# Will this change to a Trainium2 kernel pass its check?

The kernel runs 3 model parts in a row (swinl, vae, smol135) on the 8 cores of one Trainium2 chip. It is written with Tile and Bass and kept as a source tree under src/, which a build step joins into one file. The check builds it, runs it in the instruction-level simulator with the race detector on, and compares the outputs with a reference. The source before the change passes.

## The change

~~~diff
--- a/src/common/consts.py
+++ b/src/common/consts.py
@@ -1,6 +1,6 @@
 from src.common.dt import ALU, BF
 from src.common.stream import landed, ring
-EARLY = [("swinl_g_a", 6), ("swinl_b_a", 6), ("swinl_b_q", 3), ("swinl_b_k", 3)]
+EARLY = [("swinl_b_q", 3), ("swinl_b_k", 3)]
 LATE = [
     ("swinl_g_m", 6), ("swinl_b_m", 6), ("swinl_b_up", 24), ("vae_g_r1", 4), ("vae_b_r1", 4),
     ("vae_g_r2", 4), ("vae_b_r2", 4), ("vae_b_c2c", 4), ("vae_g_at", 4), ("vae_b_at", 4), ("vae_b_q", 4), ("vae_b_v", 4),
@@ -45,7 +45,7 @@
     flip = t["flip"].rearrange("p (j u) -> p j u", j=4)
     pool.affine_select(flip, flip, [[-32, 4], [1, 32]], ALU.not_equal, 1.0, base=-31, channel_multiplier=1).then_inc(done, 1)
 def clear(k):
-    k.dve.memset(k.t["vecrows1"], 0.0).then_inc(k.sem("consts.clear"), 1)
+    k.dve.memset(k.t["vecrows1"], 0.0).then_inc(k.sem("prep"), 1)
 def turn(k, part, bank):
     rows = ROWS[part]
     k.pe.wait_ge(k.sem("consts"), 2)
@@ -59,5 +59,5 @@
     k.dve.wait_ge(k.sem("consts"), 2)
     for tile, n in ((k.t["swinl.addA"], 96), (k.t["swinl.addB"], 64)):
         k.dve.tensor_copy(tile[:n], k.t["ident"][:n, :n])
-        k.dve.memset(tile[n : n + 1], 1.0).then_inc(k.sem("consts.add"), 1)
+        k.dve.memset(tile[n : n + 1], 1.0).then_inc(k.sem("prep"), 1)
 
--- a/src/common/groupnorm.py
+++ b/src/common/groupnorm.py
@@ -1,40 +1,55 @@
+from src.common import exchange
 from src.common.dt import ACT, ALU, AX
-DONE = 11
-def affine(k, n, tag, stats, gain, beta, bank, eps, on_act=False):
+GROUPS = 8
+PACKED, DONE = 5, 11
+def pack(k, n, tag, stats, bank):
     t = k.t
-    m2, e2, su, me, t1, mg, rs, a, d = (t[f"vae.{x}"][:, n] for x in ("m2", "e2", "su", "me", "t1", "mg", "rs", "a", "d"))
+    m2, su = t["vae.m2"][:, n], t["vae.su"][:, n]
     dve, s = k.dve, k.sem(tag)
-    parts = stats.rearrange("p r k (e f) -> p r k e f", f=3)
-    by_tile = lambda ap: ap.rearrange("p r k e -> p k r e")
-    means, spread = parts[:, :, :, :, 1], parts[:, :, :, :, 2]
+    parts = stats.rearrange("p k (e f) -> p k e f", f=3)
+    means, spread = parts[:, :, :, 1], parts[:, :, :, 2]
     dve.tensor_tensor(m2, means, means, ALU.mult).then_inc(s, 1)
-    dve.tensor_reduce(su[:, 0], by_tile(means), AX.XY, ALU.add).then_inc(s, 1)
+    dve.tensor_tensor(su[:, 0], means[:, :, 0], means[:, :, 1], ALU.add).then_inc(s, 1)
     dve.wait_ge(s, 1)
-    dve.scalar_tensor_tensor(e2, spread, 1.0 / 48, m2, ALU.mult, ALU.add).then_inc(s, 1)
+    dve.scalar_tensor_tensor(m2, spread, 1.0 / 48, m2, ALU.mult, ALU.add).then_inc(s, 1)
     dve.wait_ge(s, 3)
-    dve.tensor_reduce(su[:, 1], by_tile(e2), AX.XY, ALU.add).then_inc(s, 1)
+    dve.tensor_tensor(su[:, 1], m2[:, :, 0], m2[:, :, 1], ALU.add).then_inc(s, 1)
     k.pe.wait_ge(s, 4)
-    out = bank[:, 0:8].rearrange("p (two k) -> p two k", two=2)
-    k.pe.matmul(out, t["vae.group"], su, start=True, stop=True).then_inc(k.sem("gn.pe"), 1)
-    dve.wait_ge(k.sem("gn.pe"), n + 1)
-    dve.tensor_copy(me, out).then_inc(s, 1)
-    dve.wait_ge(s, 5)
-    dve.tensor_tensor(t1, me[:, 0], me[:, 0], ALU.mult).then_inc(s, 1)
+    out = bank[:GROUPS, 0:8]
+    k.pe.matmul(out, t["vae.group"], su.rearrange("p two k -> p (two k)"), start=True, stop=True).then_inc(k.sem("gn.pe"), 1)
+    dve.wait_ge(k.sem("gn.pe"), 2 * n + 1)
+    dve.tensor_copy(t["vae.row"][:GROUPS, n], out).then_inc(s, 1)
+    k.pool.wait_ge(s, PACKED)
+    exchange.gather(k, t["vae.allrows"][:GROUPS, n], t["vae.row"][:GROUPS, n], k.sem(f"{tag}.in"), k.sem("sent"))
+def affine(k, n, tag, gain, beta, bank, eps, on_act=False):
+    t = k.t
+    me, t1, rs = (t[f"vae.{x}"][:GROUPS, n] for x in ("me", "t1", "rs"))
+    mg, a, d = (t[f"vae.{x}"][:, n] for x in ("mg", "a", "d"))
+    dve, s = k.dve, k.sem(tag)
+    dve.wait_ge(k.sem(f"{tag}.in"), 16)
+    dve.tensor_reduce(me, t["vae.allrows"][:GROUPS, n].rearrange("p r f -> p f r"), AX.X, ALU.add).then_inc(s, 1)
+    mean, square = me[:, 0:4], me[:, 4:8]
     dve.wait_ge(s, 6)
-    dve.scalar_tensor_tensor(t1, me[:, 1], eps, t1, ALU.add, ALU.subtract).then_inc(s, 1)
+    dve.tensor_tensor(t1, mean, mean, ALU.mult).then_inc(s, 1)
+    dve.wait_ge(s, 7)
+    dve.scalar_tensor_tensor(t1, square, eps, t1, ALU.add, ALU.subtract).then_inc(s, 1)
+    root = rs[:, 0:4]
     if on_act:
-        k.act.wait_ge(s, 7)
-        k.act.activation(rs, t1, ACT.Ln).then_inc(k.sem("gn.log"), 1)
+        k.act.wait_ge(s, 8)
+        k.act.activation(root, t1, ACT.Ln).then_inc(k.sem("gn.log"), 1)
         k.act.wait_ge(k.sem("gn.log"), 1)
-        k.act.activation(rs, rs, ACT.Exp, scale=-0.5).then_inc(k.sem("gn.power"), 1)
+        k.act.activation(root, root, ACT.Exp, scale=-0.5).then_inc(k.sem("gn.power"), 1)
     else:
-        k.pool.wait_ge(s, 7)
-        k.pool.tensor_tensor(rs, t1, t["mhalf"][:, 0:4], ALU.pow).then_inc(k.sem("gn.power"), 1)
-    dve.tensor_tensor(mg, me[:, 0], gain, ALU.mult).then_inc(s, 1)
+        k.pool.wait_ge(s, 8)
+        k.pool.tensor_tensor(root, t1, t["mhalf"][:GROUPS, 0:4], ALU.pow).then_inc(k.sem("gn.power"), 1)
     dve.wait_ge(k.sem("gn.power"), n + 1)
-    dve.tensor_tensor(a, rs, gain, ALU.mult).then_inc(s, 1)
-    dve.wait_ge(s, 8)
-    dve.tensor_tensor(mg, mg, rs, ALU.mult).then_inc(s, 1)
+    dve.tensor_tensor(rs[:, 4:8], mean, root, ALU.mult).then_inc(s, 1)
+    out = bank[:, 0:8]
+    k.pe.wait_ge(s, 9)
+    k.pe.matmul(out, t["vae.spread"][:GROUPS], rs, start=True, stop=True).then_inc(k.sem("gn.pe"), 1)
+    dve.wait_ge(k.sem("gn.pe"), 2 * n + 2)
+    dve.tensor_tensor(a, out[:, 0:4], gain, ALU.mult)
+    dve.tensor_tensor(mg, out[:, 4:8], gain, ALU.mult).then_inc(s, 1)
     dve.wait_ge(s, 10)
     dve.tensor_tensor(d, beta, mg, ALU.subtract).then_inc(s, 1)
 
--- a/src/common/stream.py
+++ b/src/common/stream.py
@@ -1,4 +1,4 @@
-RING = 17
+RING = 18
 def ring(k, slot):
     assert 0 <= slot < RING
     return k.sem(f"ring{slot}")
--- a/src/schedule.py
+++ b/src/schedule.py
@@ -11,13 +11,13 @@
 from src.vae import loads as vae_loads
 def load(k):
     on_act, on_sp = swinl_loads.projections(k)
-    stream.issue(k, [*consts.loads(k, 0), on_act[0], *swinl_loads.value_bias(k), on_act[1]], k.act)
+    stream.issue(k, [on_act[0], *swinl_loads.first_norm(k), *consts.loads(k, 0), *swinl_loads.value_bias(k), on_act[1]], k.act)
     swinl_loads.inputs(k)
     stream.issue(k, [*on_sp, *swinl_loads.bias(k)])
     swinl_loads.own_rows(k)
     consts.clear(k)
     small = [*consts.loads(k, 1), *swinl_loads.rows(k), *vae_loads.rows(k)]
-    k.sp.wait_ge(k.sem("consts.clear"), 1)
+    k.sp.wait_ge(k.sem("prep"), 1)
     for i, one in enumerate(swinl_loads.mlp(k)):
         stream.issue(k, [one, *small[6 * i : 6 * i + 6]])
     stream.issue(k, vae_loads.all_of(k))
@@ -98,7 +98,7 @@
     ffn.total(k)
 def finish(k):
     for _, rank in exchange.arms(k.pool):
-        k.pool.wait_ge(k.sem("sent"), mixx.sent(rank) + 6 * 16 + 4 * 8)
+        k.pool.wait_ge(k.sem("sent"), mixx.sent(rank) + 8 * 16 + 4 * 8)
 def store(tc, *pairs):
     tc.no_sync_barrier()
     for arm in tc.SwitchCoreId([mybir.EngineType.SP], n=128):
--- a/src/smol135/plan.py
+++ b/src/smol135/plan.py
@@ -50,7 +50,7 @@
         ("smol.y2", [576], BF, "sffn", "end"),
     ),
     *stack(
-        206080,
+        206240,
         ("smol.onesf", [128], F32, "start", "end"),
         ("smol.maskL", [128], BF, "start", "scores"),
         ("smol.maskR", [18], BF, "start", "scores"),
--- a/src/swinl/config.py
+++ b/src/swinl/config.py
@@ -14,6 +14,7 @@
 L_BIAS = ((6, 16), (16, 16), (16, 32))
 L_UP, L_DOWN = ((9, 16), (10, 16), (11, 16)), ((12, 16), (13, 16))
 L_BV, L_ROWS = (15, 16), (15, 80)
+L_GB = (17, 32)
 B_Q, B_K, B_V = 6, 7, (3, 4, 5)
 B_S, B_PT, B_MIX = (0, 1, 2, 5), (3, 4), (6, 7)
 B_WO = ((0, 1), (2, 3))
--- a/src/swinl/ln1.py
+++ b/src/swinl/ln1.py
@@ -1,5 +1,4 @@
 from src.common import consts, norms, pe
-from src.common.consts import vec
 from src.common.dt import ACT, ALU
 from src.common.stream import landed
 from src.swinl import config as c
@@ -8,6 +7,8 @@
     xw, xn, hT, st, mv, rs = (t[f"swinl.{n}"] for n in ("xw", "xn", "hT", "st", "mv", "rs"))
     stats, power, normed = k.sem("ln1.stats"), k.sem("ln1.power"), k.sem("ln1.normed")
     turned, on_act, on_dve = k.sem("ln1.turned"), k.sem("ln1.act"), k.sem("ln1.dve")
+    k.dve.wait_ge(*landed(k, c.L_GB))
+    k.dve.tensor_copy(t["swinl.gbf"], t["swinl.gb"]).then_inc(k.sem("prep"), 1)
     def dve_normalize(i):
         n = c.ROWS[i]
         k.dve.wait_ge(power, 2 * (i + 1))
@@ -30,19 +31,19 @@
         k.pe.wait_ge(normed, i + 1)
         for kt in range(c.KT):
             out = k.bank16[kt][:, 128 * i : 128 * i + n]
-            last = k.pe.transpose(out, xn[:n, i, 128 * kt : 128 * (kt + 1)], t["ident"][:n, :n])
+            last = k.pe.transpose(out, xn[:n, i, kt :: c.KT], t["ident"][:n, :n])
             if i == 2:
                 last.then_inc(turned, 1)
     pe.warm(k, k.bank[c.B_Q], 4)
-    consts.keep(k, 0, c.B_K)
-    k.dve.wait_ge(k.sem("vecs"), 2)
+    k.dve.wait_ge(k.sem("prep"), 3)
     for kt in range(c.KT):
-        src, gain, bias = k.bank16[kt][:, : c.WIN], vec(k, "swinl_g_a", kt), vec(k, "swinl_b_a", kt)
+        src, (gain, bias) = k.bank16[kt][:, : c.WIN], (t["swinl.gbf"][:, i, kt : kt + 1] for i in (0, 1))
         if kt % 2 == 0:
-            k.act.wait_ge(k.sem("vecs"), 2)
+            k.act.wait_ge(k.sem("prep"), 3)
             k.act.wait_ge(turned, kt + 1)
             k.act.activation(hT[:, kt], src, ACT.Identity, bias=bias, scale=gain).then_inc(on_act, 1)
         else:
             k.dve.wait_ge(turned, kt + 1)
             k.dve.tensor_scalar(hT[:, kt], src, gain, bias, ALU.mult, ALU.add).then_inc(on_dve, 1)
+    consts.keep(k, 0, c.B_K)
 
--- a/src/swinl/loads.py
+++ b/src/swinl/loads.py
@@ -20,7 +20,7 @@
     bias = k.ins["swinl_b_o"][:].rearrange("(o c) -> o c", o=1)
     stream.issue(k, [(c.L_XR, xr[n : n + 1, part], bias) for part, n in enumerate(c.PART)])
 def projections(k):
-    t, w = k.t, lambda n: ktiles(k.ins[f"swinl_w_{n}"][:, :])
+    t, w = k.t, lambda n: k.ins[f"swinl_w_{n}"][:, :].rearrange("(p k) m -> p k m", k=c.KT)
     return [(c.L_Q, t["swinl.w_q"], w("q")), (c.L_V, t["swinl.w_v"], w("v"))], [(c.L_K, t["swinl.w_k"], w("k"))]
 def bias(k):
     table = lambda g: bass.AP(k.ins["swinl_pos_bias"], 4 * g * 2559 + 960, [[2559, 4], [1, 32], [1, c.SPAN]])
@@ -33,6 +33,8 @@
         *[(c.L_UP[i], t["swinl.w_up"][:, :, 1024 * i : 1024 * (i + 1)], up[:, :, 1024 * i : 1024 * (i + 1)]) for i in range(3)],
         *[(c.L_DOWN[i], t["swinl.w_down"][:, 12 * i : 12 * (i + 1)], down[:, 12 * i : 12 * (i + 1)]) for i in range(2)],
     ]
+def first_norm(k):
+    return [(c.L_GB, k.t["swinl.gb"][:, i], k.ins[f"swinl_{n}"][:].rearrange("(p k) -> p k", k=c.KT)) for i, n in enumerate(("g_a", "b_a"))]
 def value_bias(k):
     return [(c.L_BV, k.t["swinl.bv"], k.ins["swinl_b_v"][:].partition_broadcast(128))]
 def rows(k):
--- a/src/swinl/plan.py
+++ b/src/swinl/plan.py
@@ -58,12 +58,15 @@
         ("vecrows0", [128], BF, "start", "start"),
         ("vecrows1", [128], BF, "start", "wo"),
         ("vecs", [128], F32, "start", "end"),
+        ("swinl.gb", [2, 6], BF, "start", "ln1"),
+        ("swinl.gbf", [2, 6], F32, "ln1", "ln1"),
         ("mhalf", [8], F32, "start", "end"),
         ("eps", [1], F32, "start", "end"),
         ("warm", [512], BF, "start", "end"),
         ("vae.row_o", [512], BF, "start", "vout"),
         ("vae.rows_c1", [512], BF, "start", "conv1"),
-        ("vae.group", [128], F32, "start", "gather"),
+        ("vae.group", [8], F32, "start", "gather"),
+        ("vae.spread", [128], F32, "start", "query"),
         ("vae.identf", [128], F32, "start", "vout"),
     ),
 ]
--- a/src/swinl/qkv.py
+++ b/src/swinl/qkv.py
@@ -46,7 +46,7 @@
     k.dve.wait_ge(k.sem("qkv.pe"), 3 + i)
     k.dve.tensor_tensor(k.t["swinl.v"][:, i], k.bank[c.B_V[i]][:, : c.HALF], k.t["swinl.bv"], ALU.add).then_inc(k.sem("qkv.dve"), 1)
 def prepare(k):
-    k.dve.memset(k.t["swinl.qbd"], 0.0).then_inc(k.sem("qkv.clear"), 1)
+    k.dve.memset(k.t["swinl.qbd"], 0.0).then_inc(k.sem("prep"), 1)
 def first(k):
     pe_ = k.pe
     for kt in range(c.KT):
@@ -55,10 +55,12 @@
     q_matmuls(k, 0)
     pe_.wait_ge(*landed(k, c.L_K))
     k_matmuls(k, 0)
-    k.dve.tensor_scalar(k.t["swinl.bqs"], vec(k, "swinl_b_q", 0, 3), c.SCALE, None, ALU.mult).then_inc(k.sem("qkv.bqs"), 1)
-    k.dve.wait_ge(k.sem("qkv.clear"), 1)
-    k.act.wait_ge(k.sem("qkv.clear"), 1)
-    k.act.wait_ge(k.sem("qkv.bqs"), 1)
+    k.dve.wait_ge(k.sem("vecs"), 2)
+    k.act.wait_ge(k.sem("vecs"), 2)
+    k.dve.tensor_scalar(k.t["swinl.bqs"], vec(k, "swinl_b_q", 0, 3), c.SCALE, None, ALU.mult).then_inc(k.sem("prep"), 1)
+    k.dve.wait_ge(k.sem("prep"), 2)
+    k.act.wait_ge(k.sem("prep"), 2)
+    k.act.wait_ge(k.sem("prep"), 6)
     q_evacuate(k, 0, k.act, 1)
     k_evacuate(k, 0, 2)
     q_evacuate(k, 0, k.dve, 1)
--- a/src/swinl/wo.py
+++ b/src/swinl/wo.py
@@ -13,7 +13,7 @@
         cols = slice(c.COLS[part], c.COLS[part + 1])
         return [(mixall[:, 3 * hh + g, cols], w[:, 3 * hh + g, lo:hi]) for hh in (0, 1)]
     k.pe.wait_ge(*landed(k, c.L_XR))
-    k.pe.wait_ge(k.sem("consts.add"), 2)
+    k.pe.wait_ge(k.sem("prep"), 5)
     k.pe.wait_ge(*landed(k, c.L_O))
     k.pe.wait_ge(k.sem("attn.exp"), c.TILES)
     k.pe.wait_ge(k.sem("attn.copy_dve"), 9)
--- a/src/vae/attend.py
+++ b/src/vae/attend.py
@@ -1,3 +1,4 @@
+from src.common import pe
 from src.common.dt import ACT, ALU, AX
 from src.vae import config as c
 HALF = 4 * c.OWN
@@ -19,6 +20,7 @@
             )
             if ci == c.KT - 1:
                 last.then_inc(k.sem("vattn.scores"), 1)
+    pe.warm(k, k.bank[c.B_MIX[1]], 5)
     for half in (0, 1):
         k.dve.wait_ge(k.sem("vattn.scores"), half + 1)
         k.dve.tensor_reduce(mx[: c.Q, half : half + 1], k.bank[c.B_S[half]][: c.Q, :HALF], AX.X, ALU.max).then_inc(s, 1)
--- a/src/vae/config.py
+++ b/src/vae/config.py
@@ -16,7 +16,6 @@
 B_Q, B_QK = (0, 1, 6, 7), (4, 5, 0, 1)
 B_S, B_PT, B_MIX, B_MT, B_V = (6, 7), (0, 1), (4, 5), (6, 7), (0, 1, 4, 5)
 HQ, QT, QKT, MIXT, MVT = 0, 2, 4, 6, 8
-STATS = 24
-PACK1 = STATS + 8
-PACK3 = STATS + 32
+EDGES = 8
+TAIL = 32
 
--- a/src/vae/conv.py
+++ b/src/vae/conv.py
@@ -27,11 +27,7 @@
 def preload(k, func):
     k.act.activation(k.t["vae.junk"][:, 0:1], k.t["mhalf"][:, 0:1], func)
 def first_norm(k):
-    t = k.t
-    stats = t["vae.all1"][:, :, : c.STATS].rearrange("p r (k s) -> p r k s", s=6)
-    k.pe.wait_ge(k.sem("vae.consts"), 4)
-    k.dve.wait_ge(k.sem("hand.in"), 16)
-    groupnorm.affine(k, 0, "gn1", stats, vec(k, "vae_g_r1", 0, 4), vec(k, "vae_b_r1", 0, 4), k.bank[c.B_GROUP], c.EPS)
+    groupnorm.affine(k, 0, "gn1", vec(k, "vae_g_r1", 0, 4), vec(k, "vae_b_r1", 0, 4), k.bank[c.B_GROUP], c.EPS)
 def first(k):
     t = k.t
     k.act.wait_ge(k.sem("gn1"), groupnorm.DONE)
@@ -43,16 +39,14 @@
     k.pe.wait_ge(*landed(k, c.L_ROWS))
     matmuls(k, t["vae.w_c1"], t["vae.s1"], c.MID, c.B_C1, k.sem("conv1.act"), k.sem("conv1.pe"), t["vae.rows_c1"])
 def exchange_stats(k):
+    stats = k.t["vae.stats"][:, 1]
     for co in range(c.KT):
         k.dve.wait_ge(k.sem("conv1.pe"), co + 1)
-        k.dve.bn_stats(k.t["vae.mine2"][:, 6 * co : 6 * co + 6], k.bank[c.B_C1[co]][:, 1 : 1 + c.OWN]).then_inc(k.sem("gn2.stats"), 1)
-    k.pool.wait_ge(k.sem("gn2.stats"), 4)
-    exchange.gather(k, k.t["vae.all2"], k.t["vae.mine2"], k.sem("gn2.in"), k.sem("sent"))
+        k.dve.bn_stats(stats[:, co], k.bank[c.B_C1[co]][:, 1 : 1 + c.OWN]).then_inc(k.sem("gn2.stats"), 1)
+    k.dve.wait_ge(k.sem("gn2.stats"), 4)
+    groupnorm.pack(k, 1, "gn2", stats, k.bank[c.B_GROUP])
 def second_norm(k):
-    t = k.t
-    stats = t["vae.all2"].rearrange("p r (k s) -> p r k s", s=6)
-    k.dve.wait_ge(k.sem("gn2.in"), 16)
-    groupnorm.affine(k, 1, "gn2", stats, vec(k, "vae_g_r2", 0, 4), vec(k, "vae_b_r2", 0, 4), k.bank[c.B_GROUP], c.EPS)
+    groupnorm.affine(k, 1, "gn2", vec(k, "vae_g_r2", 0, 4), vec(k, "vae_b_r2", 0, 4), k.bank[c.B_GROUP], c.EPS)
 def second(k):
     t = k.t
     k.act.wait_ge(k.sem("gn2"), groupnorm.DONE)
@@ -64,8 +58,8 @@
     matmuls(k, t["vae.w_c2"], t["vae.s2"], c.OWN, c.B_C2, k.sem("conv2.act"), k.sem("conv2.pe"))
 def residual(k):
     t = k.t
-    x2, mine = t["vae.x2q"][:, :, : c.OWN], t["vae.mine3"]
-    tail = mine[:, c.STATS :].bitcast(BF).rearrange("p (k n) -> p k n", k=c.KT)
+    x2, stats = t["vae.x2q"][:, :, : c.OWN], t["vae.stats"][:, 2]
+    tail = t["vae.tail"].bitcast(BF).rearrange("p (k n) -> p k n", k=c.KT)
     s = k.sem("x2.dve")
     for co in range(c.KT):
         k.dve.wait_ge(k.sem("conv2.pe"), co + 1)
@@ -73,14 +67,15 @@
             x2[:, co], k.bank[c.B_C2[co]][:, : c.OWN], vec(k, "vae_b_c2c", co), t["vae.xT"][:, co, c.HALO : c.HALO + c.OWN], ALU.add, ALU.add,
         ).then_inc(s, 1)
         k.dve.wait_ge(s, 2 * co + 1)
-        k.dve.bn_stats(mine[:, 6 * co : 6 * co + 6], x2[:, co]).then_inc(s, 1)
+        k.dve.bn_stats(stats[:, co], x2[:, co]).then_inc(s, 1)
         k.act.wait_ge(s, 2 * co + 1)
         k.act.copy(t["vae.x2b"][:, co], x2[:, co]).then_inc(k.sem("x2.act"), 1)
     k.act.wait_ge(s, 7)
     k.act.copy(tail, x2[:, :, c.OWN - c.SHARED :]).then_inc(k.sem("x2.act"), 1)
-    k.pool.wait_ge(s, 8)
+    k.dve.wait_ge(s, 8)
+    groupnorm.pack(k, 2, "gn3", stats, k.bank[c.B_GROUP3])
     k.pool.wait_ge(k.sem("x2.act"), 5)
-    exchange.gather(k, t["vae.all3"], mine, k.sem("gn3.in"), k.sem("sent"))
+    exchange.gather(k, t["vae.tails"], t["vae.tail"], k.sem("tail.in"), k.sem("sent"))
     k.pool.wait_ge(k.sem("gn3.in"), 16)
     exchange.gather(k, t["vae.x2T"], t["vae.x2b"].rearrange("p k n -> p (k n)"), k.sem("x2T.in"), k.sem("sent"))
 
--- a/src/vae/hand.py
+++ b/src/vae/hand.py
@@ -1,4 +1,4 @@
-from src.common import exchange
+from src.common import exchange, groupnorm
 from src.common.dt import ALU, BF
 from src.vae import config as c
 def prepare(k):
@@ -7,12 +7,16 @@
     pool.memset(t["vae.identf"], 0.0).then_inc(from_, 1)
     pool.wait_ge(from_, 1)
     pool.affine_select(t["vae.identf"], t["vae.identf"], [[-1, 128]], ALU.not_equal, 1.0, base=0, channel_multiplier=1).then_inc(steps, 1)
-    g = t["vae.group"].rearrange("p (b w) -> p b w", w=16)
-    pool.memset(t["vae.group"], 1.0 / 256).then_inc(from_, 1)
-    pool.wait_ge(from_, 2)
-    pool.affine_select(g, g, [[-16, 8], [0, 16]], ALU.is_ge, 0.0, base=0, channel_multiplier=1).then_inc(from_, 1)
+    g, spread = t["vae.group"], t["vae.spread"][:8]
+    pool.memset(g, 1.0 / 256).then_inc(from_, 1)
+    pool.memset(spread, 1.0).then_inc(from_, 1)
     pool.wait_ge(from_, 3)
-    pool.affine_select(g, g, [[16, 8], [0, 16]], ALU.is_ge, 0.0, base=15, channel_multiplier=-1).then_inc(steps, 1)
+    pool.affine_select(g, g, [[-16, 8]], ALU.is_ge, 0.0, base=0, channel_multiplier=1).then_inc(from_, 1)
+    pool.affine_select(spread, spread, [[1, 128]], ALU.is_ge, 0.0, base=0, channel_multiplier=-16).then_inc(from_, 1)
+    pool.wait_ge(from_, 5)
+    pool.affine_select(g, g, [[16, 8]], ALU.is_ge, 0.0, base=15, channel_multiplier=-1).then_inc(from_, 1)
+    pool.affine_select(spread, spread, [[-1, 128]], ALU.is_ge, 0.0, base=15, channel_multiplier=16).then_inc(steps, 1)
+    pool.wait_ge(from_, 6)
 def pads(k):
     t, pool, steps = k.t, k.pool, k.sem("vae.consts")
     pool.wait_ge(k.sem("attn.mixed"), 3)
@@ -26,20 +30,23 @@
     last.then_inc(k.sem("hand.pe"), 1)
 def exchange_edges(k):
     t, s = k.t, k.sem("hand.dve")
-    xT, mine = t["vae.xT"], t["vae.mine1"]
+    xT, stats = t["vae.xT"], t["vae.stats"][:, 0]
     own = xT[:, :, c.HALO : c.HALO + c.OWN]
-    edges = mine[:, c.STATS :].bitcast(BF).rearrange("p (s k e) -> p s k e", s=2, k=c.KT)
+    edges = t["vae.edge"].bitcast(BF).rearrange("p (s k e) -> p s k e", s=2, k=c.KT)
     k.dve.wait_ge(k.sem("hand.pe"), 1)
     k.dve.tensor_copy(own, k.bank16[c.B_HAND][:, : c.KT * c.OWN].rearrange("p (k n) -> p k n", k=c.KT)).then_inc(s, 1)
     k.dve.wait_ge(s, 1)
     for kt in range(c.KT):
-        k.dve.bn_stats(mine[:, 6 * kt : 6 * kt + 6], own[:, kt]).then_inc(s, 1)
+        k.dve.bn_stats(stats[:, kt], own[:, kt]).then_inc(s, 1)
     k.dve.tensor_copy(edges[:, 0], own[:, :, : c.HALO]).then_inc(s, 1)
     k.dve.tensor_copy(edges[:, 1], own[:, :, c.OWN - c.HALO :]).then_inc(s, 1)
+    k.dve.wait_ge(s, 5)
+    k.pe.wait_ge(k.sem("vae.consts"), 2)
+    groupnorm.pack(k, 0, "gn1", stats, k.bank[c.B_GROUP])
     k.pool.wait_ge(s, 7)
-    exchange.gather(k, t["vae.all1"], mine, k.sem("hand.in"), k.sem("sent"))
+    exchange.gather(k, t["vae.edges"], t["vae.edge"], k.sem("hand.in"), k.sem("sent"))
 def edges(k):
-    xT, every = k.t["vae.xT"], k.t["vae.all1"][:, :, c.STATS :].bitcast(BF).rearrange("p r (s k e) -> p r s k e", s=2, k=c.KT)
+    xT, every = k.t["vae.xT"], k.t["vae.edges"].bitcast(BF).rearrange("p r (s k e) -> p r s k e", s=2, k=c.KT)
     k.pool.wait_ge(k.sem("hand.in"), 16)
     for _, rank in exchange.arms(k.pool):
         left, right = (rank - 1, 1) if rank else (rank, 0), (rank + 1, 0) if rank < 7 else (rank, 1)
--- a/src/vae/plan.py
+++ b/src/vae/plan.py
@@ -14,18 +14,18 @@
         176448,
         ("vae.x2T", [8, 384], BF, "start", "vattn"),
         ("vae.x2rows", [8, 512], BF, "start", "vattn"),
-        ("vae.all1", [8, 32], F32, "start", "gn1"),
-        ("vae.all2", [8, 24], F32, "start", "gn2"),
-        ("vae.all3", [8, 56], F32, "start", "query"),
+        ("vae.edges", [8, 8], F32, "start", "gn1"),
+        ("vae.tails", [8, 32], F32, "start", "query"),
+        ("vae.allrows", [3, 8, 8], F32, "start", "query"),
     ),
     *stack(
         143232,
         ("vae.xT", [4, 100], BF, "hand", "conv2"),
         ("vae.s1", [4, 100], BF, "wo", "conv1"),
         ("vae.s2", [4, 98], BF, "wo", "conv2"),
-        ("vae.mine1", [32], F32, "hand", "conv1"),
-        ("vae.mine2", [24], F32, "conv1", "conv2"),
-        ("vae.mine3", [56], F32, "conv2", "vout"),
+        ("vae.edge", [8], F32, "hand", "vout"),
+        ("vae.tail", [32], F32, "conv2", "vout"),
+        ("vae.stats", [3, 4, 6], F32, "hand", "query"),
         ("vae.x2q", [4, 112], F32, "conv2", "vout"),
         ("vae.x2b", [4, 96], BF, "conv2", "vout"),
         ("vae.x2r", [512], BF, "gather", "vout"),
@@ -38,13 +38,13 @@
         ("vae.mixT", [4, 112], BF, "vout", "vout"),
         ("vae.mvT", [4, 112], BF, "vout", "vout"),
         ("vae.y1", [512], BF, "vout", "end"),
-        ("vae.m2", [3, 8, 4, 2], F32, "gn1", "query"),
-        ("vae.e2", [3, 8, 4, 2], F32, "gn1", "query"),
-        ("vae.su", [3, 2, 4], F32, "gn1", "query"),
-        ("vae.me", [3, 2, 4], F32, "gn1", "query"),
+        ("vae.m2", [3, 4, 2], F32, "hand", "query"),
+        ("vae.su", [3, 2, 4], F32, "hand", "query"),
+        ("vae.row", [3, 8], F32, "hand", "vout"),
+        ("vae.me", [3, 8], F32, "gn1", "query"),
         ("vae.t1", [3, 4], F32, "gn1", "query"),
+        ("vae.rs", [3, 8], F32, "gn1", "query"),
         ("vae.mg", [3, 4], F32, "gn1", "query"),
-        ("vae.rs", [3, 4], F32, "gn1", "query"),
         ("vae.a", [3, 4], F32, "gn1", "vout"),
         ("vae.d", [3, 4], F32, "gn1", "vout"),
         ("vae.mx", [4], F32, "vattn", "vattn"),
--- a/src/vae/query.py
+++ b/src/vae/query.py
@@ -19,8 +19,8 @@
 def rows_of_x2(k):
     t = k.t
     x2q, identf = t["vae.x2q"], t["vae.identf"]
-    shared = t["vae.all3"][:, 7, c.STATS :].bitcast(BF).rearrange("p (k n) -> p k n", k=c.KT)
-    k.dve.wait_ge(k.sem("gn3.in"), 16)
+    shared = t["vae.tails"][:, 7].bitcast(BF).rearrange("p (k n) -> p k n", k=c.KT)
+    k.dve.wait_ge(k.sem("tail.in"), 16)
     k.dve.tensor_copy(x2q[:, :, c.OWN :], shared).then_inc(k.sem("x2.shared"), 1)
     k.pe.wait_ge(k.sem("x2.shared"), 1)
     k.pe.wait_ge(k.sem("x2.dve"), 7)
@@ -32,15 +32,15 @@
             cols = slice(128 * (kt % 2), 128 * (kt % 2) + 128)
             last = k.pe.matmul(bank[:, cols], x2q[:, kt], identf, start=kt % 2 == 0, stop=False, skip_group_check=True)
         last.then_inc(k.sem("x2r.pe"), 1)
+    pe.warm(k, k.bank[c.B_QK[1]], 3)
     for half in (0, 1):
         k.act.wait_ge(k.sem("x2r.pe"), half + 1)
         k.act.copy(t["vae.x2r"][:, 256 * half : 256 * half + 256][: c.OWN], k.bank[c.B_RES[half]][: c.OWN, :256]).then_inc(k.sem("x2r.act"), 1)
     k.pool.wait_ge(k.sem("x2r.act"), 2)
     exchange.gather(k, t["vae.x2rows"][: c.OWN], t["vae.x2r"][: c.OWN], k.sem("x2r.in"), k.sem("sent"))
 def norm(k):
-    t = k.t
-    stats = t["vae.all3"][:, :, : c.STATS].rearrange("p r (k s) -> p r k s", s=6)
-    groupnorm.affine(k, 2, "gn3", stats, vec(k, "vae_g_at", 0, 4), vec(k, "vae_b_at", 0, 4), k.bank[c.B_GROUP3], c.EPS, on_act=True)
+    groupnorm.affine(k, 2, "gn3", vec(k, "vae_g_at", 0, 4), vec(k, "vae_b_at", 0, 4), k.bank[c.B_GROUP3], c.EPS, on_act=True)
+    pe.warm(k, k.bank[c.B_QK[1]], 4)
 def project(k):
     t = k.t
     on_dve, on_act, on_pe = k.sem("tiles.dve"), k.sem("tiles.act"), k.sem("tiles.pe")
~~~

## Review

The diff merges consts.clear, consts.add, qkv.clear and qkv.bqs into one semaphore named prep and lets several waits name fixed counts of it. The diff alone shows five increments of the old semaphores turned over to prep (two of them from one line in a loop) and one added in ln1. In which order does src/schedule.py place the calls that issue these increments and waits?

~~~text
$ cat -n src/schedule.py | sed -n '1,80p'
1	from concourse import mybir
2	from src.common import consts, exchange, stream
3	from src.common.ctx import Ctx
4	from src.common.dt import ACT, BF
5	from src.smol135 import ffn, mix, prep, scores
6	from src.smol135 import loads as smol_loads
7	from src.smol135 import qkv as smol_qkv
8	from src.swinl import attn, down, ln1, ln2, mixx, out, qkv, up, wo
9	from src.swinl import loads as swinl_loads
10	from src.vae import attend, conv, hand, query, vout
11	from src.vae import loads as vae_loads
12	def load(k):
13	    on_act, on_sp = swinl_loads.projections(k)
14	    stream.issue(k, [*consts.loads(k, 0), on_act[0], *swinl_loads.value_bias(k), on_act[1]], k.act)
15	    swinl_loads.inputs(k)
16	    stream.issue(k, [*on_sp, *swinl_loads.bias(k)])
17	    swinl_loads.own_rows(k)
18	    consts.clear(k)
19	    small = [*consts.loads(k, 1), *swinl_loads.rows(k), *vae_loads.rows(k)]
20	    k.sp.wait_ge(k.sem("consts.clear"), 1)
21	    for i, one in enumerate(swinl_loads.mlp(k)):
22	        stream.issue(k, [one, *small[6 * i : 6 * i + 6]])
23	    stream.issue(k, vae_loads.all_of(k))
24	    stream.issue(k, smol_loads.cache(k, "k"))
25	    stream.issue(k, smol_loads.attention(k, (k.sem("gn2.in"), 16)))
26	    stream.issue(k, smol_loads.cache(k, "v", (k.sem("x2r.in"), 16)))
27	    stream.issue(k, smol_loads.mlp(k))
28	def swinl(k):
29	    consts.make(k)
30	    consts.turn(k, 0, 7)
31	    qkv.prepare(k)
32	    ln1.run(k)
33	    hand.prepare(k)
34	    prep.constants(k)
35	    consts.residual_tiles(k)
36	    qkv.first(k)
37	    attn.run(k)
38	    mixx.send(k, "attn.mixed")
39	    hand.pads(k)
40	    consts.turn(k, 1, 5)
41	    consts.keep(k, 1, 5)
42	    wo.run(k)
43	    ln2.statistics(k)
44	    ln2.turn(k)
45	    up.run(k)
46	    conv.preload(k, ACT.Silu)
47	    down.matmuls(k, 0, 0, 0, 24)
48	    down.evacuate(k, 0, 0)
49	def vae(k, stage0, stage1):
50	    down.matmuls(k, 0, 1, 0, 8)
51	    hand.transposes(k)
52	    hand.exchange_edges(k)
53	    down.matmuls(k, 0, 1, 8, 24)
54	    down.evacuate(k, 0, 1)
55	    hand.edges(k)
56	    out.send(k, stage0, 0)
57	    down.matmuls(k, 1, 0, 0, 12)
58	    query.turn_weights(k)
59	    conv.first_norm(k)
60	    down.matmuls(k, 1, 0, 12, 18)
61	    conv.first(k)
62	    conv.exchange_stats(k)
63	    down.matmuls(k, 1, 0, 18, 24)
64	    down.evacuate(k, 1, 0)
65	    down.matmuls(k, 1, 1, 0, 24)
66	    down.evacuate(k, 1, 1)
67	    for chunk in range(3):
68	        prep.turn_keys(k, chunk, (0, 6)[chunk % 2], (k.sem("down.y0"), 3))
69	    conv.second_norm(k)
70	    prep.turn_keys(k, 3, 6)
71	    out.send(k, stage0, 1)
72	    conv.second(k)
73	    conv.residual(k)
74	    prep.rotation(k)
75	    for chunk in range(4, 9):
76	        prep.turn_keys(k, chunk, chunk % 2, (k.sem("x2.dve"), 3), warm=2)
77	    query.rows_of_x2(k)
78	    query.norm(k)
79	    query.project(k)
80	    attend.run(k)
~~~

The diff shows only fragments of src/common/consts.py. What do the loads, keep, clear, turn and residual_tiles functions of that file do in full, and on which engine does each increment land?

~~~text
$ cat -n src/common/consts.py | sed -n '1,65p'
1	from src.common.dt import ALU, BF
2	from src.common.stream import landed, ring
3	EARLY = [("swinl_g_a", 6), ("swinl_b_a", 6), ("swinl_b_q", 3), ("swinl_b_k", 3)]
4	LATE = [
5	    ("swinl_g_m", 6), ("swinl_b_m", 6), ("swinl_b_up", 24), ("vae_g_r1", 4), ("vae_b_r1", 4),
6	    ("vae_g_r2", 4), ("vae_b_r2", 4), ("vae_b_c2c", 4), ("vae_g_at", 4), ("vae_b_at", 4), ("vae_b_q", 4), ("vae_b_v", 4),
7	    ("smol135_g_a", 5), ("smol135_g_m", 5), ("smol135_cos", 1), ("smol135_sin", 1),
8	]
9	L_EARLY = (14, 16 * len(EARLY))
10	L_LATE = (14, L_EARLY[1] + 16 * (len(LATE) + 2))
11	ROWS = [sum(n for _, n in part) for part in (EARLY, LATE)]
12	COLUMN, at_ = {}, 0
13	for name_, n_ in EARLY + LATE:
14	    COLUMN[name_], at_ = at_, at_ + n_
15	def vec(k, name, i=0, n=1):
16	    return k.t["vecs"][:, COLUMN[name] + i : COLUMN[name] + i + n]
17	def loads(k, part):
18	    tag, rows, out, row = (L_EARLY, L_LATE)[part], k.t[f"vecrows{part}"], [], 0
19	    wait = [(ring(k, L_EARLY[0]), L_EARLY[1])] if part else []
20	    for name, n in (EARLY, LATE)[part]:
21	        src = k.ins[name]
22	        flat = src[:, :].rearrange("o c -> (o c)") if len(src.shape) == 2 else src[:]
23	        size = flat.shape[0]
24	        if size == 32:
25	            out.append((tag, rows[row : row + 1, :].rearrange("o (q c) -> o q c", q=4), flat.rearrange("(o q c) -> o q c", o=1, q=1).to_broadcast([1, 4, 32])))
26	        else:
27	            full = size // 128
28	            out.append((tag, rows[row : row + full, :], flat[: 128 * full].rearrange("(r c) -> r c", c=128), *wait))
29	            if full < n:
30	                out.append((tag, rows[row + full : row + n, : size - 128 * full], flat[128 * full :].rearrange("(r c) -> r c", r=1)))
31	        row, wait = row + n, []
32	    return out
33	def make(k):
34	    t, pool, done = k.t, k.pool, k.sem("consts")
35	    steps = k.sem("consts.steps")
36	    pool.memset(t["ident"], 0.0).then_inc(steps, 1)
37	    pool.memset(t["flip"], 0.0).then_inc(steps, 1)
38	    pool.memset(t["ones"], 1.0)
39	    pool.memset(t["warm"], 0.0)
40	    pool.memset(t["eps"], 1e-5)
41	    pool.memset(t["mhalf"], -0.5).then_inc(done, 1)
42	    pool.wait_ge(steps, 1)
43	    pool.affine_select(t["ident"], t["ident"], [[-1, 128]], ALU.not_equal, 1.0, base=0, channel_multiplier=1).then_inc(done, 1)
44	    pool.wait_ge(steps, 2)
45	    flip = t["flip"].rearrange("p (j u) -> p j u", j=4)
46	    pool.affine_select(flip, flip, [[-32, 4], [1, 32]], ALU.not_equal, 1.0, base=-31, channel_multiplier=1).then_inc(done, 1)
47	def clear(k):
48	    k.dve.memset(k.t["vecrows1"], 0.0).then_inc(k.sem("consts.clear"), 1)
49	def turn(k, part, bank):
50	    rows = ROWS[part]
51	    k.pe.wait_ge(k.sem("consts"), 2)
52	    k.pe.wait_ge(*landed(k, (L_EARLY, L_LATE)[part]))
53	    k.pe.transpose(k.bank16[bank][:, :rows], k.t[f"vecrows{part}"][:rows, :], k.t["ident"][:rows, :rows]).then_inc(k.sem("vecs"), 1)
54	def keep(k, part, bank):
55	    rows, first = ROWS[part], part * ROWS[0]
56	    k.dve.wait_ge(k.sem("vecs"), 2 * part + 1)
57	    k.dve.tensor_copy(k.t["vecs"][:, first : first + rows], k.bank16[bank][:, :rows]).then_inc(k.sem("vecs"), 1)
58	def residual_tiles(k):
59	    k.dve.wait_ge(k.sem("consts"), 2)
60	    for tile, n in ((k.t["swinl.addA"], 96), (k.t["swinl.addB"], 64)):
61	        k.dve.tensor_copy(tile[:n], k.t["ident"][:n, :n])
62	        k.dve.memset(tile[n : n + 1], 1.0).then_inc(k.sem("consts.add"), 1)
~~~

The DVE issues the prep increments in this order: clear, qkv.prepare, ln1, two residual tiles, bqs. The late consts.keep read of bank 7 opens a hazard. What gates the matmuls into B_K in qkv.first?

~~~text
$ cat -n src/swinl/qkv.py | sed -n '1,80p'
1	from src.common import pe
2	from src.common.consts import vec
3	from src.common.dt import ACT, ALU
4	from src.common.stream import landed
5	from src.swinl import config as c
6	def q_matmuls(k, g):
7	    if g:
8	        k.pe.wait_ge(k.sem("qkv.dve"), (0, 1, 5)[g])
9	        k.pe.wait_ge(k.sem("qkv.act"), (0, 1, 3)[g])
10	    out = k.bank[c.B_Q][:, : c.WIN]
11	    w, hT = k.t["swinl.w_q"], k.t["swinl.hT"]
12	    pe.group(k, out, [(w[:, kt, 128 * g : 128 * (g + 1)], hT[:, kt]) for kt in range(c.KT)]).then_inc(k.sem("qkv.pe"), 1)
13	def k_matmuls(k, g):
14	    if g:
15	        k.pe.wait_ge(k.sem("qkv.act"), 2 * g)
16	    out = k.bank[c.B_K][:, : c.WIN]
17	    w, hT = k.t["swinl.w_k"], k.t["swinl.hT"]
18	    pe.group(k, out, [(w[:, kt, 128 * g : 128 * (g + 1)], hT[:, kt]) for kt in range(c.KT)]).then_inc(k.sem("qkv.pe"), 1)
19	def v_matmuls(k, i):
20	    w, hT, n = k.t["swinl.w_v"], k.t["swinl.hT"], c.ROWS[i]
21	    k.pe.wait_ge(*landed(k, c.L_V))
22	    rows = slice(128 * i, 128 * i + n)
23	    for half in range(128 // n):
24	        out = k.bank[c.B_V[i]][n * half : n * (half + 1), : c.HALF]
25	        last = pe.group(k, out, [(hT[:, kt, rows], w[:, kt]) for kt in range(c.KT)])
26	    last.then_inc(k.sem("qkv.pe"), 1)
27	def q_evacuate(k, g, engine, at):
28	    engine.wait_ge(k.sem("qkv.pe"), at)
29	    src, dst = k.bank[c.B_Q], k.t["swinl.qbd"]
30	    for j in ((0, 1) if engine is k.act else (2, 3)):
31	        rows = slice(32 * j, 32 * j + 32)
32	        out = dst[rows, g, :, rows]
33	        in_ = src[rows, : c.WIN].rearrange("p (b t) -> p b t", t=32)
34	        if engine is k.act:
35	            last = k.act.activation(out, in_, ACT.Identity, bias=k.t["swinl.bqs"][rows, g : g + 1], scale=c.SCALE)
36	        else:
37	            last = k.dve.tensor_scalar(out, in_, vec(k, "swinl_b_q", g)[rows], c.SCALE, ALU.add, ALU.mult)
38	    last.then_inc(k.sem("qkv.act" if engine is k.act else "qkv.dve"), 1)
39	def k_evacuate(k, g, at):
40	    k.act.wait_ge(k.sem("qkv.pe"), at)
41	    kT, src = k.t["swinl.kT"][:, g], k.bank[c.B_K][:, : c.WIN]
42	    k.act.activation(kT[:, 64:], src, ACT.Identity, bias=vec(k, "swinl_b_k", g))
43	    k.act.activation(kT[:, :64], src[:, 256:], ACT.Identity, bias=vec(k, "swinl_b_k", g)).then_inc(k.sem("qkv.act"), 1)
44	def v_evacuate(k, i):
45	    k.dve.wait_ge(*landed(k, c.L_BV))
46	    k.dve.wait_ge(k.sem("qkv.pe"), 3 + i)
47	    k.dve.tensor_tensor(k.t["swinl.v"][:, i], k.bank[c.B_V[i]][:, : c.HALF], k.t["swinl.bv"], ALU.add).then_inc(k.sem("qkv.dve"), 1)
48	def prepare(k):
49	    k.dve.memset(k.t["swinl.qbd"], 0.0).then_inc(k.sem("qkv.clear"), 1)
50	def first(k):
51	    pe_ = k.pe
52	    for kt in range(c.KT):
53	        pe_.wait_ge(k.sem("ln1.dve" if kt % 2 else "ln1.act"), kt // 2 + 1)
54	    pe_.wait_ge(*landed(k, c.L_Q))
55	    q_matmuls(k, 0)
56	    pe_.wait_ge(*landed(k, c.L_K))
57	    k_matmuls(k, 0)
58	    k.dve.tensor_scalar(k.t["swinl.bqs"], vec(k, "swinl_b_q", 0, 3), c.SCALE, None, ALU.mult).then_inc(k.sem("qkv.bqs"), 1)
59	    k.dve.wait_ge(k.sem("qkv.clear"), 1)
60	    k.act.wait_ge(k.sem("qkv.clear"), 1)
61	    k.act.wait_ge(k.sem("qkv.bqs"), 1)
62	    q_evacuate(k, 0, k.act, 1)
63	    k_evacuate(k, 0, 2)
64	    q_evacuate(k, 0, k.dve, 1)
~~~

The consts lines show keep waits on vecs and reads bank16 of the given bank. In src/swinl/ln1.py, what stands before and after the moved keep, and which increments of ln1.act and ln1.dve can release the projections?

~~~text
$ cat -n src/swinl/ln1.py | sed -n '1,50p'
1	from src.common import consts, norms, pe
2	from src.common.consts import vec
3	from src.common.dt import ACT, ALU
4	from src.common.stream import landed
5	from src.swinl import config as c
6	def run(k):
7	    t = k.t
8	    xw, xn, hT, st, mv, rs = (t[f"swinl.{n}"] for n in ("xw", "xn", "hT", "st", "mv", "rs"))
9	    stats, power, normed = k.sem("ln1.stats"), k.sem("ln1.power"), k.sem("ln1.normed")
10	    turned, on_act, on_dve = k.sem("ln1.turned"), k.sem("ln1.act"), k.sem("ln1.dve")
11	    def dve_normalize(i):
12	        n = c.ROWS[i]
13	        k.dve.wait_ge(power, 2 * (i + 1))
14	        norms.normalize(k, xn[:n, i], xw[:n, i], mv[:n, i, 0:1], rs[:n, i, 0:1]).then_inc(normed, 1)
15	    for i, n in enumerate(c.ROWS):
16	        k.dve.wait_ge(*landed(k, c.L_X[i]))
17	        norms.row_stats(k, st[:n, i], mv[:n, i], [xw[:n, i, 0:384], xw[:n, i, 384:768]], stats)
18	        k.dve.wait_ge(stats, 3 * i + 2)
19	        k.dve.bn_aggr(mv[:n, i], st[:n, i]).then_inc(stats, 1)
20	        if i:
21	            dve_normalize(i - 1)
22	    dve_normalize(2)
23	    k.act.preload_act_table_set("natural_log_exp_and_others")
24	    k.act.wait_ge(k.sem("consts"), 1)
25	    for i, n in enumerate(c.ROWS):
26	        k.act.wait_ge(stats, 3 * (i + 1))
27	        norms.rstd(k, rs[:n, i, 0:1], mv[:n, i, 1:2], t["eps"][:n], power, 2 * (i + 1))
28	    for i, n in enumerate(c.ROWS):
29	        pe.warm(k, k.bank[c.B_Q], 4 if i == 0 else 2)
30	        k.pe.wait_ge(normed, i + 1)
31	        for kt in range(c.KT):
32	            out = k.bank16[kt][:, 128 * i : 128 * i + n]
33	            last = k.pe.transpose(out, xn[:n, i, 128 * kt : 128 * (kt + 1)], t["ident"][:n, :n])
34	            if i == 2:
35	                last.then_inc(turned, 1)
36	    pe.warm(k, k.bank[c.B_Q], 4)
37	    consts.keep(k, 0, c.B_K)
38	    k.dve.wait_ge(k.sem("vecs"), 2)
39	    for kt in range(c.KT):
40	        src, gain, bias = k.bank16[kt][:, : c.WIN], vec(k, "swinl_g_a", kt), vec(k, "swinl_b_a", kt)
41	        if kt % 2 == 0:
42	            k.act.wait_ge(k.sem("vecs"), 2)
43	            k.act.wait_ge(turned, kt + 1)
44	            k.act.activation(hT[:, kt], src, ACT.Identity, bias=bias, scale=gain).then_inc(on_act, 1)
45	        else:
46	            k.dve.wait_ge(turned, kt + 1)
47	            k.dve.tensor_scalar(hT[:, kt], src, gain, bias, ALU.mult, ALU.add).then_inc(on_dve, 1)
~~~

In ln1, keep now follows the last ln1.dve increment, and qkv.first waits for ln1.act, ln1.dve, L_Q and L_K before k_matmuls writes bank 7. Those lines show no wait on vecs by the PE. Do group and warm in src/common/pe.py add one?

~~~text
$ cat -n src/common/pe.py | sed -n '1,40p'
1	def group(k, out, pairs, start=True, stop=True):
2	    last = None
3	    for i, (lhsT, rhs) in enumerate(pairs):
4	        last = k.pe.matmul(out, lhsT, rhs, start=start and i == 0, stop=stop and i == len(pairs) - 1)
5	    return last
6	def warm(k, out, times=1):
7	    n = out.shape[1]
8	    for _ in range(times):
9	        k.pe.matmul(out, k.t["ident"], k.t["warm"][:, :n], start=True, stop=True, skip_group_check=True)
~~~

The printed ln1 lines have keep at line 37, ahead of the hT loop; the diff places it last there on the DVE. Which lines of src use the semaphores vecs, ln1.dve and ln1.act, and does any wait by the PE name vecs?

~~~text
$ grep -rnE '"vecs"|ln1\.dve|ln1\.act|B_K\b|bank16\[' src
src/swinl/config.py:17:B_Q, B_K, B_V = 6, 7, (3, 4, 5)
src/swinl/ln2.py:29:    k.pe.wait_ge(k.sem("vecs"), 4)
src/swinl/ln2.py:34:            bank = k.bank16[c.B_LN2[part][kt % 2]][:, 128 * (kt // 2) : 128 * (kt // 2) + n]
src/swinl/ln2.py:39:            src = k.bank16[c.B_LN2[part][kt % 2]][:, 128 * (kt // 2) : 128 * (kt // 2) + n]
src/swinl/attn.py:39:    bank, p = k.bank16[c.B_PT[q % RING_T]], k.t["swinl.p"].rearrange("p (q two) r -> p q (two r)", two=2)
src/swinl/attn.py:127:    out, in_ = k.t["swinl.pT"][:, q // 5 % 2, q % 5], k.bank16[c.B_PT[q % RING_T]][:, :640]
src/swinl/plan.py:60:        ("vecs", [128], F32, "start", "end"),
src/swinl/qkv.py:16:    out = k.bank[c.B_K][:, : c.WIN]
src/swinl/qkv.py:41:    kT, src = k.t["swinl.kT"][:, g], k.bank[c.B_K][:, : c.WIN]
src/swinl/qkv.py:53:        pe_.wait_ge(k.sem("ln1.dve" if kt % 2 else "ln1.act"), kt // 2 + 1)
src/swinl/ln1.py:10:    turned, on_act, on_dve = k.sem("ln1.turned"), k.sem("ln1.act"), k.sem("ln1.dve")
src/swinl/ln1.py:32:            out = k.bank16[kt][:, 128 * i : 128 * i + n]
src/swinl/ln1.py:37:    consts.keep(k, 0, c.B_K)
src/swinl/ln1.py:38:    k.dve.wait_ge(k.sem("vecs"), 2)
src/swinl/ln1.py:40:        src, gain, bias = k.bank16[kt][:, : c.WIN], vec(k, "swinl_g_a", kt), vec(k, "swinl_b_a", kt)
src/swinl/ln1.py:42:            k.act.wait_ge(k.sem("vecs"), 2)
src/vae/vout.py:15:        bank = k.bank16[c.B_MT[kt % 2]][:, 128 * (kt // 2) : 128 * (kt // 2) + c.Q]
src/vae/vout.py:18:        src = k.bank16[c.B_MT[kt % 2]][:, 128 * (kt // 2) : 128 * (kt // 2) + c.Q]
src/vae/query.py:11:        bank = k.bank16[c.B_KT[co % 2]]
src/vae/hand.py:23:    bank, y0 = k.bank16[c.B_HAND], k.t["swinl.y0"]
src/vae/hand.py:33:    k.dve.tensor_copy(own, k.bank16[c.B_HAND][:, : c.KT * c.OWN].rearrange("p (k n) -> p k n", k=c.KT)).then_inc(s, 1)
src/vae/attend.py:41:        out = k.bank16[c.B_PT[r // 4]][: c.OWN, c.Q * (r % 4) : c.Q * (r % 4 + 1)]
src/vae/attend.py:47:    k.act.copy(flat[: c.OWN, : 4 * c.Q], k.bank16[c.B_PT[0]][: c.OWN, : 4 * c.Q]).then_inc(k.sem("vattn.pT"), 1)
src/vae/attend.py:49:    k.dve.tensor_copy(flat[: c.OWN, 4 * c.Q :], k.bank16[c.B_PT[1]][: c.OWN, : 4 * c.Q]).then_inc(k.sem("vattn.pT_dve"), 1)
src/schedule.py:113:SECOND_TOO = {"vae.y1", "vae.identf", "vae.junk", "ident", "vecs", "mhalf"}
src/common/consts.py:16:    return k.t["vecs"][:, COLUMN[name] + i : COLUMN[name] + i + n]
src/common/consts.py:53:    k.pe.transpose(k.bank16[bank][:, :rows], k.t[f"vecrows{part}"][:rows, :], k.t["ident"][:rows, :rows]).then_inc(k.sem("vecs"), 1)
src/common/consts.py:56:    k.dve.wait_ge(k.sem("vecs"), 2 * part + 1)
src/common/consts.py:57:    k.dve.tensor_copy(k.t["vecs"][:, first : first + rows], k.bank16[bank][:, :rows]).then_inc(k.sem("vecs"), 1)
src/smol135/ffn.py:10:    bank = k.bank16[c.B_MT][:, : 5 * c.TOK].rearrange("p (k n) -> p k n", k=5)
src/smol135/ffn.py:64:    turned = k.bank16[c.B_MT][: c.HID, : 2 * c.TOK].rearrange("p (m n) -> p m n", m=2)
src/smol135/qkv.py:11:    bank = k.bank16[c.B_X][:, : 4 * c.TOK].rearrange("p (k n) -> p k n", k=4)
src/smol135/prep.py:65:        last = k.pe.transpose(k.bank16[bank][:, 128 * (i - lo) : 128 * (i - lo + 1)], kc[:, i], k.t["ident"])
src/smol135/prep.py:68:    k.act.copy(kc[:, lo:hi].rearrange("p i s -> p (i s)"), k.bank16[bank][:, : 128 * (hi - lo)]).then_inc(k.sem("keys.act"), 1)
~~~

In src no PE wait on vecs stands between keep and k_matmuls. The diff rewrites conv.first_norm and drops its PE wait for vae.consts 4; hand.exchange_edges gains a PE wait for 2. In src/vae/conv.py, which waits stand before the convolution matmuls that read the pads?

~~~text
$ cat -n src/vae/conv.py | sed -n '1,80p'
1	from src.common import exchange, groupnorm
2	from src.common.consts import vec
3	from src.common.dt import ACT, ALU, BF
4	from src.common.stream import landed
5	from src.vae import config as c
6	def matmuls(k, w, s, width, banks, ready, done, rows=None):
7	    if rows is not None:
8	        for co in range(c.KT):
9	            k.pe.matmul(k.bank[banks[co]][:, :width], rows[:2, 128 * co : 128 * (co + 1)], k.t["ones"][:2, :width], start=True, stop=False)
10	    for ci in range(c.KT):
11	        k.pe.wait_ge(ready, ci + 1)
12	        for co in range(c.KT):
13	            for j in range(3):
14	                last = k.pe.matmul(
15	                    k.bank[banks[co]][:, :width], w[:, c.KT * j + ci, 128 * co : 128 * (co + 1)], s[:, ci, j : j + width],
16	                    start=rows is None and ci == j == 0, stop=ci == c.KT - 1 and j == 2,
17	                )
18	            if ci == c.KT - 1:
19	                last.then_inc(done, 1)
20	def silu(k, n, out, src, margin, done):
21	    a, d = k.t["vae.a"][:, n], k.t["vae.d"][:, n]
22	    width = out.shape[2]
23	    for _, rank in exchange.arms(k.act):
24	        lo, hi = margin if rank == 0 else 0, width - margin if rank == 7 else width
25	        for ci in range(c.KT):
26	            k.act.activation(out[:, ci, lo:hi], src(ci)[:, lo:hi], ACT.Silu, bias=d[:, ci : ci + 1], scale=a[:, ci : ci + 1]).then_inc(done, 1)
27	def preload(k, func):
28	    k.act.activation(k.t["vae.junk"][:, 0:1], k.t["mhalf"][:, 0:1], func)
29	def first_norm(k):
30	    t = k.t
31	    stats = t["vae.all1"][:, :, : c.STATS].rearrange("p r (k s) -> p r k s", s=6)
32	    k.pe.wait_ge(k.sem("vae.consts"), 4)
33	    k.dve.wait_ge(k.sem("hand.in"), 16)
34	    groupnorm.affine(k, 0, "gn1", stats, vec(k, "vae_g_r1", 0, 4), vec(k, "vae_b_r1", 0, 4), k.bank[c.B_GROUP], c.EPS)
35	def first(k):
36	    t = k.t
37	    k.act.wait_ge(k.sem("gn1"), groupnorm.DONE)
38	    k.act.wait_ge(k.sem("hand.edges"), 2)
39	    k.act.wait_ge(k.sem("vae.consts"), 4)
40	    silu(k, 0, t["vae.s1"], lambda ci: t["vae.xT"][:, ci], c.HALO, k.sem("conv1.act"))
41	    k.pe.wait_ge(*landed(k, c.L_C1))
42	    k.pe.wait_ge(k.sem("kT.act"), 4)
43	    k.pe.wait_ge(*landed(k, c.L_ROWS))
44	    matmuls(k, t["vae.w_c1"], t["vae.s1"], c.MID, c.B_C1, k.sem("conv1.act"), k.sem("conv1.pe"), t["vae.rows_c1"])
45	def exchange_stats(k):
46	    for co in range(c.KT):
47	        k.dve.wait_ge(k.sem("conv1.pe"), co + 1)
48	        k.dve.bn_stats(k.t["vae.mine2"][:, 6 * co : 6 * co + 6], k.bank[c.B_C1[co]][:, 1 : 1 + c.OWN]).then_inc(k.sem("gn2.stats"), 1)
49	    k.pool.wait_ge(k.sem("gn2.stats"), 4)
50	    exchange.gather(k, k.t["vae.all2"], k.t["vae.mine2"], k.sem("gn2.in"), k.sem("sent"))
51	def second_norm(k):
52	    t = k.t
53	    stats = t["vae.all2"].rearrange("p r (k s) -> p r k s", s=6)
54	    k.dve.wait_ge(k.sem("gn2.in"), 16)
55	    groupnorm.affine(k, 1, "gn2", stats, vec(k, "vae_g_r2", 0, 4), vec(k, "vae_b_r2", 0, 4), k.bank[c.B_GROUP], c.EPS)
56	def second(k):
57	    t = k.t
58	    k.act.wait_ge(k.sem("gn2"), groupnorm.DONE)
59	    silu(k, 1, t["vae.s2"], lambda ci: k.bank[c.B_C1[ci]][:, : c.MID], 1, k.sem("conv2.act"))
60	    k.act.preload_act_table_set("natural_log_exp_and_others")
61	    k.pe.wait_ge(*landed(k, c.L_C2))
62	    k.pe.wait_ge(k.sem("keys.act"), 4)
63	    k.pe.wait_ge(k.sem("down.y0"), 4)
64	    matmuls(k, t["vae.w_c2"], t["vae.s2"], c.OWN, c.B_C2, k.sem("conv2.act"), k.sem("conv2.pe"))
65	def residual(k):
66	    t = k.t
67	    x2, mine = t["vae.x2q"][:, :, : c.OWN], t["vae.mine3"]
68	    tail = mine[:, c.STATS :].bitcast(BF).rearrange("p (k n) -> p k n", k=c.KT)
69	    s = k.sem("x2.dve")
70	    for co in range(c.KT):
71	        k.dve.wait_ge(k.sem("conv2.pe"), co + 1)
72	        k.dve.scalar_tensor_tensor(
73	            x2[:, co], k.bank[c.B_C2[co]][:, : c.OWN], vec(k, "vae_b_c2c", co), t["vae.xT"][:, co, c.HALO : c.HALO + c.OWN], ALU.add, ALU.add,
74	        ).then_inc(s, 1)
75	        k.dve.wait_ge(s, 2 * co + 1)
76	        k.dve.bn_stats(mine[:, 6 * co : 6 * co + 6], x2[:, co]).then_inc(s, 1)
77	        k.act.wait_ge(s, 2 * co + 1)
78	        k.act.copy(t["vae.x2b"][:, co], x2[:, co]).then_inc(k.sem("x2.act"), 1)
79	    k.act.wait_ge(s, 7)
80	    k.act.copy(tail, x2[:, :, c.OWN - c.SHARED :]).then_inc(k.sem("x2.act"), 1)
~~~

The checker that judges the order of keep and k_matmuls has not been read. Which pages of docs describe the race detector, its view of PSUM and of the order of two engines?

~~~text
$ grep -rnE '[Rr]ace detect|data race|[Rr]aces\b|happens.before|vector clock' docs
(library or docs, not printed)
~~~

The search of docs pointed to docs/trainium-docs/memories/02-psum.md lines 189 and 206; line 206 says that the simulator's race detector reports accesses of two engines to one bank and quadrant of PSUM that nothing orders. How exactly do the neighbouring lines define the order and the report?

~~~text
$ cat -n docs/trainium-docs/memories/02-psum.md | sed -n '180,215p'
(library or docs, not printed)
~~~

The PSUM page says unordered accesses of two engines to one bank quadrant are reported, that Tile orders accesses to a bank on its own, and that the author of a raw bacc kernel has to place the semaphores; it left the detector's clock unshown. Whether Tile adds waits of its own between keep and k_matmuls depends on how the phases are wrapped. Do the last lines of src/schedule.py wrap load and swinl in a critical section, and which comes first?

~~~text
$ cat -n src/schedule.py | sed -n '80,150p'
80	    attend.run(k)
81	    vout.run(k)
82	    vout.send(k, stage1)
83	def smol135(k):
84	    smol_qkv.tokens(k)
85	    smol_qkv.norm(k)
86	    smol_qkv.project(k)
87	    smol_qkv.rotate(k)
88	    scores.matmuls(k)
89	    smol_qkv.values(k)
90	    scores.softmax(k)
91	    mix.matmuls(k)
92	    mix.gather(k)
93	    conv.preload(k, ACT.Silu)
94	    ffn.project(k)
95	    ffn.norm(k)
96	    ffn.hidden(k)
97	    ffn.down(k)
98	    ffn.total(k)
99	def finish(k):
100	    for _, rank in exchange.arms(k.pool):
101	        k.pool.wait_ge(k.sem("sent"), mixx.sent(rank) + 6 * 16 + 4 * 8)
102	def store(tc, *pairs):
103	    tc.no_sync_barrier()
104	    for arm in tc.SwitchCoreId([mybir.EngineType.SP], n=128):
105	        if arm.logical % 8 == 0:
106	            for out, src in pairs:
107	                tc.nc.sync.dma_start(out, src)
108	    tc.no_sync_barrier()
109	FIRST_ONLY = {f"smol.{n}" for n in ("i2", "sign", "cosin")}
110	FIRST_TOO = FIRST_ONLY | {
111	    f"smol.{n}" for n in ("kc", "vc", "w_qk", "w_v", "w_o", "w_gu", "w_dn", "onesf", "maskL", "maskR", "own", "sel", "rot", "xo", "q2", "p")
112	}
113	SECOND_TOO = {"vae.y1", "vae.identf", "vae.junk", "ident", "vecs", "mhalf"}
114	def run(tc, ins, outs):
115	    k = Ctx(tc, ins, outs)
116	    stage0 = tc.nc.dram_tensor("y0_stage", [1280, 768], BF)
117	    stage1 = tc.nc.dram_tensor("y1_stage", [768, 512], BF)
118	    first = [ap for name, ap in k.t.items() if not name.startswith("smol.") or name in FIRST_TOO] + k.bank + [stage0[:, :], stage1[:, :]]
119	    second = [ap for name, ap in k.t.items() if name.startswith("smol.") and name not in FIRST_ONLY or name in SECOND_TOO] + k.bank
120	    with tc.tile_critical(done={(k.sem("vout.y1_act"), 1): first, (k.sem("vout.y1_dve"), 1): first}):
121	        load(k)
122	        swinl(k)
123	        vae(k, stage0, stage1)
124	        out.arrived(k)
125	    store(tc, (outs[0][:, :], stage0[:, :]))
126	    with tc.tile_critical(done={(k.sem("y2.act"), 1): second, (k.sem("y2.dve"), 1): second}):
127	        smol135(k)
128	        finish(k)
129	        vout.arrived(k)
130	    store(tc, (outs[1][:, :], stage1[:, :]), (outs[2][:, :], k.t["smol.y2"][:16]))
~~~

Where in lib/concourse does PsumBankConflict stand?

~~~text
$ grep -rnE 'PsumBankConflict|happens_before|DataRace|RaceCondition|race_detector' lib/concourse
(library or docs, not printed)
~~~

The search pointed to lib/concourse/race_detector.pyi lines 41 to 53. Does the stub define PsumBankConflict by order or by time?

~~~text
$ cat -n lib/concourse/race_detector.pyi | sed -n '1,80p'
(library or docs, not printed)
~~~

For two engines the stub answers by order: PsumBankConflict covers their accesses to one bank and 32-partition quadrant that nothing orders (its other case, two matmuls from different row tiles, is not this pair). Keep on the DVE reads bank 7 after the last ln1.dve increment, and k_matmuls on the PE writes bank 7 with no wait on vecs. Does the check report this pair?

## Verdict

1. The change moves consts.keep (DVE read of bank 7, consts.py 57) behind the hT loop of ln1, merges four semaphores into prep, and sends group sums instead of raw statistics.
2. Before, keep preceded every ln1.dve increment. The PE waits at qkv.py 53 therefore put keep ahead of k_matmuls(0), which writes bank 7 (B_K, config.py 17).
3. Now keep follows the third ln1.dve increment. Before k_matmuls(0) the PE waits for ln1.act, ln1.dve, L_Q and L_K. q_matmuls(0), pe.group and pe.warm add no wait. The grep for vecs shows a PE wait at ln2.py 29 alone. Nothing orders the read and the write, and their bytes overlap too. In time, keep likely finishes first, but the detector judges order (race_detector.pyi 44-49). This weighs most: it likely fires.
4. prep: the DVE issues clear, qkv.prepare, gbf, two residual tiles, bqs, so waits 1, 2, 3, 5, 6 match. The prep point is closed.
5. vae.consts: the ACT still waits for 4 in conv.first (39) before conv1.act releases the PE. The vae.consts point is closed.
6. Open: how the gather treats 8 partitions and its sent count, and the attend banks; weighed lower.

Forecast: data race.

## The check

~~~text
tile_stack_swinl_vae_smol135.py: 42 modules, 1945 lines
E   concourse.bass_interp.WorkerRaceCondition: Worker process crashed during simulation: 1 (exit code 1), 2 (exit code 1), 3 (exit code 1), 4 (exit code 1), 5 (exit code 1), 6 (exit code 1), 7 (exit code 1), 8 (exit code 1)
E   Worker 1 raised bass_rust.PsumBankConflict: PSUM bank conflict (core 0): PE WRITE(bank7) and the earlier DVE READ(bank7) both use PSUM bank 7, partitions 0-31, and nothing orders them: the earlier instruction is DVE instruction #19 and engine PE is only synchronized with DVE instructions through #18. Two engines may not access one 2048-byte PSUM bank within the same 32-partition quadrant at the same time, reads included and whether or not their bytes overlap (here partitions 0-127 on DVE and 0-127 on PE): the bank is one single-ported RAM per partition and the hardware does not arbitrate. On trn2 the NEFF runs to completion and NRT reports TRAINIUM_NC_ERROR_TYPE_PSUM_COLLISION (NRT_EXEC_COMPLETED_WITH_ERR, code 1004), a colliding read can return corrupted data and a colliding Activation or DVE write is mostly dropped; measured for every pairing of a PE write, an Activation read or write and a DVE read or write in one block, clean across quadrants and across banks. Order the two with a semaphore wait, or put them on different banks. (neuron-cc's scheduler fences such pairs, in a p
E   Prior Instruction I-4019 : DVE TensorCopy wait:S[vecs]>=1 out=[dt.float32@timed_kernel/vecs_136_set:[[128, 128], [1, 6]]] in=[dt.bfloat16@bank7_set:[[1024, 128], [1, 6]]]  update:S[vecs]++1 layer=timed_kernel
E   Current Instruction I-4129 :  PE Matmult wait:S[ring4]>=16 out=[dt.float32@bank7_set:[[512, 128], [1, 320]]] in=[dt.bfloat16@timed_kernel/swinl_hT_102_set:[[1920, 128], [1, 320]], dt.bfloat16@timed_kernel/swinl_w_k_97_set:[[2304, 128], [1, 128]]] start_tensor_calc=True stop_tensor_calc=False tile_size=(128, 128) tile_position=(0, 0)  layer=timed_kernel
E   Prior READ AP: PhysicalAccessPattern(ap=[[1024, 128], [1, 6]], offset=0, dtype=dt.bfloat16, dynamic_ap_info=None, memref='bank7', memsetref='bank7_set', shape_register=None, bass_ap=None)
E   Current WRITE AP: PhysicalAccessPattern(ap=[[512, 128], [1, 320]], offset=0, dtype=dt.float32, dynamic_ap_info=None, memref='bank7', memsetref='bank7_set', shape_register=None, bass_ap=None)
E   Prior Instruction Traceback:
E     File "test_sim_stack_swinl_vae_smol135.py", line 1161, in test_tile_stack_swinl_vae_smol135
E       _rtest()
E     File "test_sim_stack_swinl_vae_smol135.py", line 867, in test_tile_stack_swinl_vae_smol135
E       _ret = tile_stack_swinl_vae_smol135_kernel(tc, ins, outs)
E     File "src/main.py:16, in tile_stack_swinl_vae_smol135_kernel
E       schedule__run(tc, ins, outs)
E     File "src/schedule.py:122, in schedule__run
E       schedule__swinl(k)
E     File "src/schedule.py:32, in schedule__swinl
E       swinl_ln1__run(k)
E     File "src/swinl/ln1.py:48, in swinl_ln1__run
E       common_consts__keep(k, 0, swinl_config__B_K)
E     File "src/common/consts.py:57, in common_consts__keep
E       k.dve.tensor_copy(k.t["vecs"][:, first : first + rows], k.bank16[bank][:, :rows]).then_inc(k.sem("vecs"), 1)
E   Current Instruction Traceback:
E     File "test_sim_stack_swinl_vae_smol135.py", line 1161, in test_tile_stack_swinl_vae_smol135
E       _rtest()
E     File "test_sim_stack_swinl_vae_smol135.py", line 867, in test_tile_stack_swinl_vae_smol135
E       _ret = tile_stack_swinl_vae_smol135_kernel(tc, ins, outs)
E     File "src/main.py:16, in tile_stack_swinl_vae_smol135_kernel
E       schedule__run(tc, ins, outs)
E     File "src/schedule.py:122, in schedule__run
E       schedule__swinl(k)
E     File "src/schedule.py:36, in schedule__swinl
E       swinl_qkv__first(k)
E     File "src/swinl/qkv.py:57, in swinl_qkv__first
E       swinl_qkv__k_matmuls(k, 0)
E     File "src/swinl/qkv.py:18, in swinl_qkv__k_matmuls
E       common_pe__group(k, out, [(w[:, kt, 128 * g : 128 * (g + 1)], hT[:, kt]) for kt in range(swinl_config__KT)]).then_inc(k.sem("qkv.pe"), 1)
E     File "src/common/pe.py:4, in common_pe__group
E       last = k.pe.matmul(out, lhsT, rhs, start=start and i == 0, stop=stop and i == len(pairs) - 1)
E   (The other workers' errors are in this exception's `raised`, and on stderr.)
1 failed
~~~

## Finding the cause

The check reported the pair: the PE write of bank 7 in qkv.py 18 and the DVE read in consts.py 57, DVE instruction 19 against a clock of 18. This patch adds one PE wait for vecs 2 before k_matmuls(0). Does the kernel then pass, or does another pair appear?

The message names the matmul of k_matmuls(0) (qkv.py 18, PE write of bank 7) and the earlier TensorCopy of consts.keep (consts.py 57, DVE read of bank 7), with the PE synchronized to the DVE only through instruction 18 while the copy is 19. The change moved keep behind the hT loop, to ln1.py 48, so the last ln1.dve increment now precedes the copy. The PE waits at the start of qkv.first cover that increment and L_Q and L_K, but not the copy. Before the change, keep stood ahead of each DVE step of the hT loop, and those same waits ordered it. The copy raises vecs to 2, and no PE wait for that value stood before k_matmuls(0).

~~~diff
--- a/src/swinl/qkv.py
+++ b/src/swinl/qkv.py
@@ -54,6 +54,7 @@
     pe_.wait_ge(*landed(k, c.L_Q))
     q_matmuls(k, 0)
     pe_.wait_ge(*landed(k, c.L_K))
+    pe_.wait_ge(k.sem("vecs"), 2)
     k_matmuls(k, 0)
     k.dve.wait_ge(k.sem("vecs"), 2)
     k.act.wait_ge(k.sem("vecs"), 2)
~~~

The bank 7 conflict between keep and k_matmuls(0) should go away, because the PE waits for the increment of the copy itself. The kernel likely passes; the gathers of 8 partitions, the sent count and the warm matmuls in the attend phase are the parts that have not been closed.

~~~text
tile_stack_swinl_vae_smol135.py: 42 modules, 1946 lines
Relative error of output 0 in the simulator: 4.072e-03
Relative error of output 1 in the simulator: 4.730e-03
Relative error of output 2 in the simulator: 5.930e-03
1 passed
~~~

## Why

In src/swinl/ln1.py the change moved consts.keep behind the hT loop and let the loop's ACT steps wait for prep instead of vecs. The DVE copy in keep reads bank 7 (src/common/consts.py, line 57), and k_matmuls(0) in src/swinl/qkv.py has the PE write that bank. The PE waited for ln1.act, ln1.dve, L_Q and L_K; the last ln1.dve increment now came before the copy, and none of these covered it. The check raised PsumBankConflict: the copy was DVE instruction 19, the PE synchronized only through 18. With one added PE wait for vecs at 2, which the copy raises, the kernel passed.

In these versions, the bank 7 write failed where all DVE increments awaited by the PE preceded the copy, and held where it awaited the copy's own increment or a later DVE one.

Read before the verdict: src/schedule.py:1-80, src/common/consts.py:1-65, src/swinl/qkv.py:1-80, src/swinl/ln1.py:1-50, src/common/pe.py:1-40, src/vae/conv.py:1-80, docs/trainium-docs/memories/02-psum.md:180-215, src/schedule.py:80-150, lib/concourse/race_detector.pyi:1-80.
